# Will this change to a Trainium2 kernel pass its check?

The kernel runs 3 model parts in a row (unet, mamba780, pythia1b) on the 8 cores of one Trainium2 chip. It is written with Tile and Bass and kept as a source tree under src/, which a build step joins into one file. The check builds it, runs it in the instruction-level simulator with the race detector on, and compares the outputs with a reference. The source before the change passes.

## The change

~~~diff
--- a/src/mamba/conv.py
+++ b/src/mamba/conv.py
@@ -1,16 +1,17 @@
 from src.common.kernel import ACT, ALU
 TAPS = (3, 4, 0, 1, 2)
 LEFT = 8
+PLACE = (1, 2, 0, 3, 4)
 def pad(k):
     k.dve.memset(k.sb["uS"][:, :, 0:LEFT], 0.0).then_inc(k.sem("mc.dv"), 1)
 def scale(k, x):
     v = k.dve
     v.wait_ge(k.sem("mn.dv"), 2)
-    v.wait_ge(k.sem("mj.pe"), 2 + x)
+    v.wait_ge(k.sem("mj.pe"), 2 + PLACE[x])
     v.tensor_tensor(k.sb["uS"][:, x, LEFT : LEFT + 384], k.ps[1 + x][:, 0:384], k.sb["Rb"][:], ALU.mult).then_inc(k.sem("mc.dv"), 1)
 def taps(k, x):
     pe, s = k.pe, k.sb
-    pe.wait_ge(k.sem("mc.dv"), 2 + x)
+    pe.wait_ge(k.sem("mc.dv"), 2 + PLACE[x])
     for j in range(4):
         at = LEFT - 3 + j
         mm = pe.matmul(k.ps[1 + x][:, 0:384], s["dg"][:, 4 * TAPS[x] + j], s["uS"][:, x, at : at + 384], start=(j == 0), stop=(j == 3))
--- a/src/mamba/decay.py
+++ b/src/mamba/decay.py
@@ -21,6 +21,10 @@
     v.wait_ge(dv, 3)
     na = s["na"][:].unsqueeze(1).to_broadcast([128, 3, 6])
     v.scalar_tensor_tensor(blocks(s["da"][:]), blocks(s["dt"][:]), -1.0, na, ALU.mult, ALU.mult).then_inc(dv, 1)
+    v.wait_ge(dv, 4)
+    v.tensor_copy(s["dah"][:], s["da"][:]).then_inc(dv, 1)
+    v.wait_ge(dv, 5)
+    v.tensor_tensor(s["dal"][:], s["da"][:], s["dah"][:], ALU.subtract).then_inc(dv, 1)
 def cumulate(k, bank):
     s, pe, v, a, dv, ac = k.sb, k.pe, k.dve, k.act, k.sem("md.dv"), k.sem("md.ac")
     pe.wait_ge(dv, 4)
@@ -29,28 +33,28 @@
     v.wait_ge(k.sem("md.pe"), 1)
     v.tensor_scalar(s["nrl"][:], bank[:, 0:18], -1.0, None, ALU.mult).then_inc(dv, 1)
     v.tensor_copy(s["tot"][:], bank[:, 18:36]).then_inc(dv, 1)
-    v.wait_ge(dv, 6)
+    v.wait_ge(dv, 8)
     v.tensor_tensor(s["de"][:], s["tot"][:], s["nrl"][:], ALU.add).then_inc(dv, 1)
-    a.wait_ge(dv, 7)
+    a.wait_ge(dv, 9)
     a.activation(s["er"][:], s["nrl"][:], ACT.Exp, scale=-1.0).then_inc(ac, 1)
     a.activation(s["de"][:], s["de"][:], ACT.Exp).then_inc(ac, 1)
     a.activation(s["et"][:], s["tot"][:], ACT.Exp).then_inc(ac, 1)
-def fades(k, ring):
+def fades(k, g, bank):
     s, pe, a, fp, fa = k.sb, k.pe, k.act, k.sem("mf.pe"), k.sem("mf.ac")
-    for g in range(5):
-        n = 4 if g < 4 else 2
-        bank = ring[g % 2]
-        if g == 0:
-            pe.wait_ge(k.sem("md.dv"), 7)
-        elif g >= 2:
-            pe.wait_ge(fa, 4 * (g - 1))
-        pe.matmul(bank[:, 0 : 128 * n], s["eye_bf"][:], s["mask4"][:, 0 : 128 * n], start=True, stop=False)
-        for i in range(n):
-            q = 4 * g + i
-            mm = pe.matmul(bank[:, 128 * i : 128 * i + 128], s["da"][:, q : q + 1].to_broadcast([128, 128]), s["tri"][:], start=False, stop=(i == n - 1))
-        mm.then_inc(fp, 1)
-        a.wait_ge(fp, g + 1)
-        for i in range(n):
-            q = 4 * g + i
-            a.activation(s["E"][:, q], bank[:, 128 * i : 128 * i + 128], ACT.Exp, bias=s["nrl"][:, q : q + 1]).then_inc(fa, 1)
+    n = 4 if g < 4 else 2
+    if g == 0:
+        pe.wait_ge(k.sem("md.dv"), 9)
+    elif g >= 2:
+        pe.wait_ge(fa, 4 * (g - 1))
+    pe.matmul(bank[:, 0 : 128 * n], s["eye_bf"][:], s["mask4"][:, 0 : 128 * n], start=True, stop=False)
+    for i in range(n):
+        q = 4 * g + i
+        for term in ("dah", "dal"):
+            mm = pe.matmul(bank[:, 128 * i : 128 * i + 128], s[term][:, q : q + 1].to_broadcast([128, 128]), s["tri_bf"][:], start=False,
+                           stop=(i == n - 1 and term == "dal"))
+    mm.then_inc(fp, 1)
+    a.wait_ge(fp, g + 1)
+    for i in range(n):
+        q = 4 * g + i
+        a.activation(s["E"][:, q], bank[:, 128 * i : 128 * i + 128], ACT.Exp, bias=s["nrl"][:, q : q + 1]).then_inc(fa, 1)
 
--- a/src/mamba/gate.py
+++ b/src/mamba/gate.py
@@ -5,7 +5,7 @@
     k.act.activation(k.sb["sz"][:, c], bank[:, 0:MINE], ACT.Silu, scale=k.sb["rst"][:, c : c + 1]).then_inc(k.sem("mg.ac"), 1)
 def gate(k, c, bank):
     s, v, a = k.sb, k.dve, k.act
-    v.wait_ge(k.sem("ms.pe"), 8 - c)
+    v.wait_ge(k.sem("ms.pe"), 10 - 2 * c)
     v.wait_ge(k.sem("mg.ac"), 3 - c)
     y = bank[:, 0:MINE]
     if c:
@@ -26,17 +26,19 @@
         mm = pe.transpose(b[:, 128 * m : 128 * m + 128], s["mg"][:, c, 128 * m : 128 * m + 128], s["eye_bf"][:])
     mm.then_inc(k.sem("mg.pe"), 1)
     v.wait_ge(k.sem("mg.pe"), n)
-    for lo, hi in ((104, 128), (0, 104)) if c == 2 else ((0, 128),):
-        gain = s["gcol"][:, 14:17].unsqueeze(2).to_broadcast([128, 3, hi - lo])
-        src = b[:, 0:384].rearrange("p (m t) -> p m t", m=3)[:, :, lo:hi]
-        v.tensor_tensor(s["gT"][:, :, 128 * c + lo : 128 * c + hi], src, gain, ALU.mult).then_inc(k.sem("mg.t"), 1)
+    src = b[:, 0:384].rearrange("p (m t) -> p m t", m=3)
+    gain = s["gcol"][:, 14:17].unsqueeze(2)
+    if c == 2:
+        v.tensor_tensor(s["gT24"][:], src[:, :, 104:128], gain.to_broadcast([128, 3, 24]), ALU.mult).then_inc(k.sem("mg.t"), 1)
+    v.tensor_tensor(s["gT"][:, :, 128 * c : 128 * c + 128], src, gain.to_broadcast([128, 3, 128]), ALU.mult).then_inc(k.sem("mg.t"), 1)
 def send24(k):
     s, p = k.sb, k.pool
     how = dict(remote_sem=k.sem("mg.r24"), local_sem=k.sem("mg.l"))
     p.wait_ge(k.sem("mg.sq"), 1)
     p.remote_dma_broadcast_einops(s["ssg24"][:].unsqueeze(2), s["ssq"][104:128, 2:3], repeat="R p i -> S p R i", **how)
     p.wait_ge(k.sem("mg.t"), 1)
-    p.remote_dma_broadcast_einops(s["G24"][:], s["gT"][:, :, 360:384], repeat="R p m t -> S p (R m) t", **how)
+    dst = s["G24"][:].rearrange("p (r m) t -> p r (m t)", r=8)
+    p.remote_dma_broadcast_einops(dst, s["gT24"][:].rearrange("p m t -> p (m t)"), repeat="R p f -> S p R f", **how)
 def send(k):
     s, p = k.sb, k.pool
     how = dict(remote_sem=k.sem("mg.r"), local_sem=k.sem("mg.l"))
--- a/src/mamba/norm.py
+++ b/src/mamba/norm.py
@@ -2,17 +2,15 @@
 from src.common.kernel import ACT, ALU
 from src.mamba.config import CH, CHUNKS, EPS
 GATHER = 4
-SPLIT = (("mn.sqp", range(0, 2)), ("mn.sqd", range(2, 6)), ("mn.sqa", range(6, 10)))
+SPLIT = (("mn.sqd", range(0, 6)), ("mn.sqa", range(6, 10)))
 def squares(k):
     y, sq = k.sb["yT"], k.sb["sq"]
-    for eng in (k.pool, k.dve, k.act):
+    for eng in (k.dve, k.act):
         for piece, value in (("A", 48), ("F", 96), ("B", 48)):
             eng.wait_ge(arrival(k, GATHER, piece), value)
     for ch in SPLIT[0][1]:
-        k.pool.tensor_tensor(sq[:, ch], y[:, ch], y[:, ch], ALU.mult).then_inc(k.sem("mn.sqp"), 1)
+        k.dve.tensor_tensor(sq[:, ch], y[:, ch], y[:, ch], ALU.mult).then_inc(k.sem("mn.sqd"), 1)
     for ch in SPLIT[1][1]:
-        k.dve.tensor_tensor(sq[:, ch], y[:, ch], y[:, ch], ALU.mult).then_inc(k.sem("mn.sqd"), 1)
-    for ch in SPLIT[2][1]:
         k.act.activation(sq[:, ch], y[:, ch], ACT.Square).then_inc(k.sem("mn.sqa"), 1)
 def sums(k, bank):
     s, pe, v, tp, dv = k.sb, k.pe, k.dve, k.sem("mn.pe"), k.sem("mn.dv")
--- a/src/mamba/plan.py
+++ b/src/mamba/plan.py
@@ -6,6 +6,7 @@
 KC = CHUNKS + EXTRA
 PLAN = pack("CONST", 4096, [("tri", (P, 128), F32), ("ones_f", (P, 128), F32), ("mask4", (P, 512), BF), ("mask_f", (P, 512), F32)])
 PLAN += pack("MW", 0, [("win", (P, KC, WIDTH), BF)])
+PLAN += pack("CONST", 1632, [("tri_bf", (P, 128), BF), ("dah", (P, 18), BF), ("dal", (P, 18), BF)])
 PLAN += pack("MO", 0, [("wom", (P, 24, OUT), BF)])
 PLAN += pack("UG", 0, [("G", (P, 24, 384), BF)])
 PLAN += pack("UA", 6400, [
@@ -16,7 +17,7 @@
     ("link", (P, 384), BF), ("put2", (P, 2, 128), BF), ("y1a", (P, 3, OUT_A), BF), ("y1b", (P, 3, OUT_B), BF), ("xb", (P, 3, OUT_B), BF),
     ("G24", (P, 24, 24), BF), ("ssg24", (24, 8), F32), ("y24", (24, OUT), BF), ("x24", (24, OUT), BF)])
 PLAN += pack("MA", 0, [("sq", (P, CHUNKS, 384), BF)])
-PLAN += pack("MA", 0, [("sz", (P, 3, MINE), BF), ("mg", (P, 3, MINE), BF), ("gT", (P, 3, 384), BF), ("sqj", (P, MINE), BF)])
+PLAN += pack("MA", 0, [("sz", (P, 3, MINE), BF), ("mg", (P, 3, MINE), BF), ("gT", (P, 3, 384), BF), ("gT24", (P, 3, 24), BF), ("sqj", (P, MINE), BF)])
 PLAN += pack("MA", 7680, [("Rb", (P, 384), F32), ("uS", (P, 5, 392), BF), ("valT", (P, 3, 384), BF), ("putT", (P, 384), BF), ("getT", (P, 384), BF)])
 PLAN += pack("MA", 16992, [
     ("dg", (P, 20, 128), BF), ("dskip", (P, 3, 128), BF), ("mvrow", (17, 128), BF), ("trow", (4, 640), BF), ("brow3", (1, 18), BF),
--- a/src/mamba/prep.py
+++ b/src/mamba/prep.py
@@ -41,6 +41,7 @@
     v.memset(s["wcol"][:, 0:1], 2.0)
     v.memset(s["wcol"][0:96, 1:2], 2.0)
     v.memset(s["wcol"][0:16, 8:10], 2.0)
+    v.tensor_copy(s["tri_bf"][:], s["tri"][:])
     v.tensor_copy(s["sel"][:], s["selx"][:]).then_inc(dv, 1)
 def diagonals(k):
     s, v = k.sb, k.dve
--- a/src/mamba/ssd.py
+++ b/src/mamba/ssd.py
@@ -4,10 +4,24 @@
     return ap.rearrange("p (h e) -> p h e", h=HEADS)
 def over(col, c, n):
     return col[:, HEADS * c : HEADS * c + HEADS].unsqueeze(2).to_broadcast([128, HEADS, n])
+def link(k, bank):
+    s, pe, a, v = k.sb, k.pe, k.act, k.dve
+    pe.wait_ge(k.sem("mc.ac"), 2)
+    for c in range(3):
+        t = slice(128 * c, 128 * c + 128)
+        mm = pe.matmul(bank[:, t], s["putT"][:, t], s["getT"][:, t])
+    mm.then_inc(k.sem("ms.pe"), 1)
+    a.wait_ge(k.sem("ms.pe"), 1)
+    a.copy(s["link"][:], bank[:, 0:384]).then_inc(k.sem("ms.ac"), 1)
+    v.wait_ge(k.sem("ms.ac"), 1)
+    for c in range(3):
+        v.wait_ge(k.sem("mf.ac"), 6 * c + 6)
+        e = s["E"][:, 6 * c : 6 * c + 6]
+        v.tensor_tensor(e, e, s["link"][:, 128 * c : 128 * c + 128].unsqueeze(1).to_broadcast([128, HEADS, 128]), ALU.mult).then_inc(k.sem("ms.dv"), 1)
 def turn(k):
-    s, pe, sp, ac = k.sb, k.pe, k.sem("ms.pe"), k.sem("mc.ac")
+    s, pe, sp = k.sb, k.pe, k.sem("ms.pe")
     b4, b5, eye = k.ps[4][:].bitcast(BF), k.ps[5][:].bitcast(BF), s["eye_bf"]
-    pe.wait_ge(ac, 5)
+    pe.wait_ge(k.sem("mc.ac"), 5)
     for c in range(3):
         for m in range(3):
             dst = (b4[:, 512 * c : 512 * c + 384] if c < 2 else b5[:, 0:384])[:, 128 * m : 128 * m + 128]
@@ -17,36 +31,23 @@
     for c in range(2):
         mm = pe.transpose(b5[:, 512 + 128 * c : 640 + 128 * c], s["putT"][:, 128 * c : 128 * c + 128], eye[:])
     mm.then_inc(sp, 1)
-    for c in range(3):
-        t = slice(128 * c, 128 * c + 128)
-        mm = pe.matmul(k.ps[3][:, t], s["putT"][:, t], s["getT"][:, t])
-    mm.then_inc(sp, 1)
 def values(k):
-    s, v, a, sp, dv, ac = k.sb, k.dve, k.act, k.sem("ms.pe"), k.sem("ms.dv"), k.sem("ms.ac")
+    s, v, a, sp, dv = k.sb, k.dve, k.act, k.sem("ms.pe"), k.sem("ms.dv")
     b4, b5 = k.ps[4][:].bitcast(BF), k.ps[5][:].bitcast(BF)
-    v.wait_ge(k.sem("md.dv"), 3)
-    for c in range(3):
-        v.wait_ge(sp, 1 if c < 2 else 2)
-        src = b4[:, 512 * c : 512 * c + 384] if c < 2 else b5[:, 0:384]
-        v.tensor_tensor(heads(s["vald"][:, c]), heads(src), over(s["dt"], c, HEAD), ALU.mult).then_inc(dv, 1)
+    a.wait_ge(sp, 3)
+    a.copy(s["put2"][:].rearrange("p c n -> p (c n)"), b5[:, 512:768]).then_inc(k.sem("ms.ac"), 1)
+    v.wait_ge(sp, 2)
+    for c in range(2):
+        v.tensor_tensor(heads(s["vald"][:, c]), heads(b4[:, 512 * c : 512 * c + 384]), over(s["dt"], c, HEAD), ALU.mult).then_inc(dv, 1)
     v.wait_ge(k.sem("md.ac"), 7)
     for c in range(2):
-        v.wait_ge(dv, c + 1)
+        v.wait_ge(dv, 4 + c)
         v.tensor_tensor(heads(s["vald2"][:, c]), heads(s["vald"][:, c]), over(s["de"], c, HEAD), ALU.mult).then_inc(dv, 1)
-    a.wait_ge(sp, 3)
-    a.copy(s["link"][:], k.ps[3][:, 0:384]).then_inc(ac, 1)
-    a.wait_ge(dv, 3)
-    a.copy(s["put2"][:].rearrange("p c n -> p (c n)"), b5[:, 512:768]).then_inc(ac, 1)
-def mask(k, c):
-    s, v = k.sb, k.dve
-    v.wait_ge(k.sem("mf.ac"), 6 * c + 6)
-    v.wait_ge(k.sem("ms.ac"), 1)
-    e = s["E"][:, 6 * c : 6 * c + 6]
-    link = s["link"][:, 128 * c : 128 * c + 128].unsqueeze(1).to_broadcast([128, HEADS, 128])
-    v.tensor_tensor(e, e, link, ALU.mult).then_inc(k.sem("ms.dv"), 1)
+    v.wait_ge(k.sem("ms.ac"), 2)
+    v.tensor_tensor(heads(s["vald"][:, 2]), heads(b5[:, 0:384]), over(s["dt"], 2, HEAD), ALU.mult).then_inc(dv, 1)
 def states(k, bank1, bank2):
     s, pe, v, sp, dv = k.sb, k.pe, k.dve, k.sem("ms.pe"), k.sem("ms.dv")
-    pe.wait_ge(dv, 5)
+    pe.wait_ge(dv, 7)
     pe.wait_ge(k.sem("ms.ac"), 2)
     for c, bank in enumerate((bank1, bank2)):
         pe.matmul(bank[:, 0:MINE], s["put2"][:, c], s["vald2"][:, c]).then_inc(sp, 1)
@@ -58,17 +59,20 @@
     v.tensor_tensor(s["S2"][:], s["Rb"][:], bank2[:, 0:MINE], ALU.add).then_inc(dv, 1)
 def inside(k, c, bank):
     s, pe = k.sb, k.pe
-    pe.wait_ge(k.sem("ms.dv"), 8 - c)
+    pe.wait_ge(k.sem("ms.dv"), 8)
     for m in range(3):
         pe.matmul(bank[:, 128 * m : 128 * m + 128], s["valT"][:, m, 128 * c : 128 * c + 128], s["dskip"][:, m], start=(m == 0), stop=False, skip_group_check=True)
     for h in range(HEADS):
         mm = pe.matmul(bank[:, HEAD * h : HEAD * h + HEAD], s["E"][:, 6 * c + h], s["vald"][:, c, HEAD * h : HEAD * h + HEAD],
                        start=False, stop=(h == HEADS - 1), skip_group_check=True)
     mm.then_inc(k.sem("ms.pe"), 1)
+def carried_pe(k, c, bank):
+    k.pe.wait_ge(k.sem("ms.dv"), 11)
+    k.pe.matmul(bank[:, 0:MINE], k.sb["getT"][:, 128 * c : 128 * c + 128], k.sb["S2" if c == 2 else "S1"][:]).then_inc(k.sem("ms.pe"), 1)
+def carried_dve(k, c, bank):
+    k.dve.wait_ge(k.sem("ms.pe"), 11 - 2 * c)
+    k.dve.tensor_tensor(heads(k.sb["ysum"][:, c - 1]), heads(bank[:, 0:MINE]), over(k.sb["er"], c, HEAD), ALU.mult).then_inc(k.sem("ms.dv"), 1)
 def carried(k, c, bank):
-    s, pe, v, n = k.sb, k.pe, k.dve, 3 - c
-    pe.wait_ge(k.sem("ms.dv"), 11)
-    pe.matmul(bank[:, 0:MINE], s["getT"][:, 128 * c : 128 * c + 128], s["S2" if c == 2 else "S1"][:]).then_inc(k.sem("ms.pe"), 1)
-    v.wait_ge(k.sem("ms.pe"), 8 + n)
-    v.tensor_tensor(heads(s["ysum"][:, c - 1]), heads(bank[:, 0:MINE]), over(s["er"], c, HEAD), ALU.mult).then_inc(k.sem("ms.dv"), 1)
+    carried_pe(k, c, bank)
+    carried_dve(k, c, bank)
 
--- a/src/schedule.py
+++ b/src/schedule.py
@@ -52,54 +52,62 @@
     proj.begin(k)
     got = output.send_rows(k, y0)
     proj.dt(k, b[0])
+    proj.channels(k, b[3], 384)
+    norm.sums(k, b[7])
     for x in range(2):
         proj.channels(k, b[1 + x], 768 + 128 * x)
-    norm.sums(k, b[7])
-    proj.channels(k, b[3], 384)
     norm.spread(k, b[6])
     decay.steps(k, b[0])
     m_conv.pad(k)
+    m_conv.scale(k, 2)
+    decay.cumulate(k, b[0])
     for x in range(2):
         m_conv.scale(k, x)
-    decay.cumulate(k, b[0])
-    for m in (1, 2):
+    for g, m in ((0, 1), (1, 2)):
+        decay.fades(k, g, (b[7], b[0])[g % 2])
         proj.channels(k, b[3 + m], 384 + 128 * m)
-    for x in (2, 3, 4):
+    for x in (3, 4):
         m_conv.scale(k, x)
-    decay.fades(k, (b[7], b[0]))
+    for g, tiles in ((2, (0, 1)), (3, (2,)), (4, (3, 4))):
+        decay.fades(k, g, (b[7], b[0])[g % 2])
+        for x in tiles:
+            m_conv.taps(k, x)
     load_table(k, SILU)
     for x in range(5):
-        m_conv.taps(k, x)
         m_conv.activate(k, x)
-    for i, bank, sem, value in ((2, b[6], "mn.dv", 2), (1, b[1], "mc.ac", 1), (0, b[2], "mc.ac", 2)):
-        proj.gate(k, bank, i, sem, value)
-    k.pe.wait_ge(k.sem("mf.ac"), 18)
-    m_output.residual24(k, b[7])
-    m_output.residual(k, b[0])
+    proj.gate(k, b[6], 2, "mn.dv", 2)
+    ssd.link(k, b[7])
+    ssd.turn(k)
+    proj.gate(k, b[1], 1, "mc.ac", 1)
+    m_output.residual24(k, b[0])
+    m_output.residual(k, b[3])
     k.sp.wait_ge(k.sem("mo.xp"), 1)
-    stream.issue(k, pythia.L_PO, pythia.last(k))
-    ssd.turn(k)
+    weights = pythia.last(k)
     ssd.values(k)
-    for c in (2, 1, 0):
-        ssd.mask(k, c)
+    proj.gate(k, b[2], 0, "mc.ac", 2)
+    stream.issue(k, pythia.L_PO, weights[0:2])
+    gate.silu(k, 2, b[6])
     ssd.states(k, b[7], b[0])
-    for i, bank in ((2, b[6]), (1, b[1]), (0, b[2])):
+    for i, bank in ((1, b[1]), (0, b[2])):
         gate.silu(k, i, bank)
     ssd.inside(k, 2, b[4])
     ssd.carried(k, 2, b[7])
     gate.gate(k, 2, b[4])
     ssd.inside(k, 1, b[5])
-    ssd.carried(k, 1, b[0])
+    ssd.carried_pe(k, 1, b[0])
     ssd.inside(k, 0, b[3])
     gate.turn(k, 2, b[6])
+    ssd.carried_dve(k, 1, b[0])
     gate.send24(k)
     for c, bank, out in ((1, b[5], b[1]), (0, b[3], b[2])):
         gate.gate(k, c, bank)
         gate.turn(k, c, out)
-    gate.send(k)
     k.pe.wait_ge(k.sem("mg.out"), 1)
     m_output.last24(k, b[4])
     m_output.hand_over(k)
+    gate.send(k)
+    k.sp.wait_ge(k.sem("mo.r"), 32)
+    stream.issue(k, pythia.L_DN1, weights[2:])
     k.sp.wait_ge(k.sem("un.own"), 16)
     on_rank0_wait(k, "un.rows", got)
 def pythia_layer(k, y1):
~~~

## Review

The change reorders the mamba layer, adds tiles tri_bf, dah, dal and gT24, and renumbers semaphore waits. Which helpers surround the changed block of src/schedule.py from line 52 on?

~~~text
$ cat -n src/schedule.py | sed -n '1,80p'
1	from src.common import arena, stream
2	from src.common.exchange import PIECES, arrival, on_rank0_wait, sends_done
3	from src.common.kernel import BF
4	from src.common.tables import EXP, GELU, SILU, load_table
5	from src.mamba import conv as m_conv, decay, gate, norm, output as m_output, plan as mamba, prep, proj, ssd
6	from src.pythia import attention as p_attention, ffn, norm as p_norm, output as p_output, plan as pythia, prep as p_prep, qkv as p_qkv
7	from src.unet import attention, conv, load, output, plan as unet
8	def after_gather(k, n):
9	    k.sp.wait_ge(arrival(k, n, "B"), 16 * (n // 2 + 1))
10	def unet_layer(k):
11	    load.dmas(k)
12	    weights = unet.loads(k)
13	    stream.issue(k, 0, weights[0 : unet.L_Q])
14	    load.turn(k)
15	    prep.columns_begin(k)
16	    conv.block1(k)
17	    load.vectors(k)
18	    prep.dmas(k)
19	    p_prep.dmas(k)
20	    conv.convolve1(k)
21	    after_gather(k, 0)
22	    stream.issue(k, unet.L_Q, weights[unet.L_Q :])
23	    stream.issue(k, pythia.L_KP, pythia.early(k))
24	    conv.block2(k)
25	    prep.columns(k, k.ps[7])
26	    prep.diagonals(k)
27	    k.pe.wait_ge(k.sem("un.h"), 2)
28	    p_prep.columns(k, k.ps[1])
29	    after_gather(k, 1)
30	    stream.issue(k, mamba.FIRST, mamba.loads(k))
31	    conv.convolve2(k)
32	    conv.block3(k)
33	    prep.gains(k, range(0, 5))
34	    k.pe.wait_ge(k.sem("pp.dv"), 1)
35	    p_prep.keys(k, (k.ps[0], k.ps[1]))
36	    k.pe.wait_ge(k.sem("pk.ac"), 6)
37	    after_gather(k, 2)
38	    stream.issue(k, mamba.L_O, mamba.output_loads(k))
39	    stream.issue(k, pythia.L_Q, pythia.resident(k))
40	    attention.run(k)
41	    conv.send(k, 3, "gB", 256)
42	    prep.gains(k, range(5, 10))
43	    prep.repeats(k)
44	    output.project(k)
45	def mamba_layer(k, y0):
46	    b = k.ps
47	    after_gather(k, 4)
48	    stream.issue(k, pythia.L_UP0, pythia.up(k, 0))
49	    stream.issue(k, pythia.L_UP1, pythia.up(k, 1))
50	    output.turn_rows(k)
51	    norm.squares(k)
52	    proj.begin(k)
53	    got = output.send_rows(k, y0)
54	    proj.dt(k, b[0])
55	    for x in range(2):
56	        proj.channels(k, b[1 + x], 768 + 128 * x)
57	    norm.sums(k, b[7])
58	    proj.channels(k, b[3], 384)
59	    norm.spread(k, b[6])
60	    decay.steps(k, b[0])
61	    m_conv.pad(k)
62	    for x in range(2):
63	        m_conv.scale(k, x)
64	    decay.cumulate(k, b[0])
65	    for m in (1, 2):
66	        proj.channels(k, b[3 + m], 384 + 128 * m)
67	    for x in (2, 3, 4):
68	        m_conv.scale(k, x)
69	    decay.fades(k, (b[7], b[0]))
70	    load_table(k, SILU)
71	    for x in range(5):
72	        m_conv.taps(k, x)
73	        m_conv.activate(k, x)
74	    for i, bank, sem, value in ((2, b[6], "mn.dv", 2), (1, b[1], "mc.ac", 1), (0, b[2], "mc.ac", 2)):
75	        proj.gate(k, bank, i, sem, value)
76	    k.pe.wait_ge(k.sem("mf.ac"), 18)
77	    m_output.residual24(k, b[7])
78	    m_output.residual(k, b[0])
79	    k.sp.wait_ge(k.sem("mo.xp"), 1)
80	    stream.issue(k, pythia.L_PO, pythia.last(k))
~~~

The change adds four tiles to src/mamba/plan.py. Which tiles lie beside tri_bf, dah, dal and gT24?

~~~text
$ cat -n src/mamba/plan.py | sed -n '1,60p'
1	from concourse import bass
2	from src.common.arena import pack
3	from src.common.kernel import BF, F32, P
4	from src.mamba.config import BC, CHUNKS, DT, EXTRA, MINE, OUT, OUT_A, OUT_B, U, WIDTH, Z
5	from src.unet.plan import LOADS as UNET_LOADS
6	KC = CHUNKS + EXTRA
7	PLAN = pack("CONST", 4096, [("tri", (P, 128), F32), ("ones_f", (P, 128), F32), ("mask4", (P, 512), BF), ("mask_f", (P, 512), F32)])
8	PLAN += pack("MW", 0, [("win", (P, KC, WIDTH), BF)])
9	PLAN += pack("MO", 0, [("wom", (P, 24, OUT), BF)])
10	PLAN += pack("UG", 0, [("G", (P, 24, 384), BF)])
11	PLAN += pack("UA", 6400, [
12	    ("E", (P, 18, 128), BF), ("vald", (P, 3, MINE), BF), ("vald2", (P, 2, MINE), BF), ("S1", (P, MINE), BF), ("S2", (P, MINE), BF),
13	    ("ysum", (P, 2, MINE), F32)])
14	PLAN += pack("UA", 19456, [("wcol", (P, 10), BF), ("sel", (P, 4, OUT_B), BF)])
15	PLAN += pack("UG", 18432, [
16	    ("link", (P, 384), BF), ("put2", (P, 2, 128), BF), ("y1a", (P, 3, OUT_A), BF), ("y1b", (P, 3, OUT_B), BF), ("xb", (P, 3, OUT_B), BF),
17	    ("G24", (P, 24, 24), BF), ("ssg24", (24, 8), F32), ("y24", (24, OUT), BF), ("x24", (24, OUT), BF)])
18	PLAN += pack("MA", 0, [("sq", (P, CHUNKS, 384), BF)])
19	PLAN += pack("MA", 0, [("sz", (P, 3, MINE), BF), ("mg", (P, 3, MINE), BF), ("gT", (P, 3, 384), BF), ("sqj", (P, MINE), BF)])
20	PLAN += pack("MA", 7680, [("Rb", (P, 384), F32), ("uS", (P, 5, 392), BF), ("valT", (P, 3, 384), BF), ("putT", (P, 384), BF), ("getT", (P, 384), BF)])
21	PLAN += pack("MA", 16992, [
22	    ("dg", (P, 20, 128), BF), ("dskip", (P, 3, 128), BF), ("mvrow", (17, 128), BF), ("trow", (4, 640), BF), ("brow3", (1, 18), BF),
23	    ("gcol", (P, 17), F32), ("tapc", (P, 20), F32), ("b18", (P, 18), F32), ("skc", (P, 3), F32), ("rst", (P, 3), F32),
24	    ("dx", (P, 18), F32), ("dl", (P, 18), F32), ("dt", (P, 18), F32), ("da", (P, 18), F32), ("na", (P, 6), F32), ("nrl", (P, 18), F32),
25	    ("tot", (P, 18), F32), ("er", (P, 18), F32), ("de", (P, 18), F32), ("et", (P, 18), F32), ("ssq", (P, 3), F32),
26	    ("ssg", (P, 8, 3), F32), ("rs", (P, 3), F32), ("rs24", (24, 1), F32), ("selx", (P, 4, OUT_B), F32)])
27	EARLY = UNET_LOADS
28	FIRST = EARLY + 1
29	L_Z, L_ZX, L_U, L_UX, L_BC, L_BCX, L_DT, L_DTX, L_O = range(FIRST, FIRST + 9)
30	LOADS = FIRST + 9
31	def _rows(dst, src):
32	    by = src.rearrange("(r q) n -> r q n", q=160)
33	    return [(dst[:, 0:8], src.rearrange("(r q) n -> q r n", q=160)[0:128])] + [(dst[:, 8 + h], by[:, 128 + h : 160 : 2]) for h in range(2)]
34	def _extra(dst, src):
35	    last = src[1408:1440].rearrange("(c h) n -> c h n", h=2)
36	    return [(dst[:, 10], src[1280:1408]), (dst[0:96, 11], src[1440:1536]), (dst[0:16, 12:14], last)]
37	def loads(k):
38	    win, w = k.sb["win"], {x: k.ins[f"mamba780_w_{x}"] for x in ("z", "u", "dt")}
39	    mine = w["u"][:, bass.ds(k.rank(k.sp) * MINE, MINE)]
40	    out = []
41	    for at, n, src in ((Z, MINE, w["z"]), (U, MINE, mine), (BC, 256, w["u"][:, 3072:3328]), (DT, 6, w["dt"])):
42	        out += [_rows(win[:, :, at : at + n], src[0:1280]), _extra(win[:, :, at : at + n], src)]
43	    return out
44	def output_loads(k):
45	    w, rank = k.sb["wom"], k.rank(k.sp)
46	    by = k.ins["mamba780_w_o"].rearrange("(k p) n -> p k n", p=128)
47	    a, b = by[:, :, bass.ds(rank * OUT_A, OUT_A)], by[:, :, bass.ds(rank * OUT_B + 1280, OUT_B)]
48	    return [[(w[:, 0:12, 0:OUT_A], a[:, 0:12]), (w[:, 12:24, 0:OUT_A], a[:, 12:24]), (w[:, :, OUT_A:OUT], b)]]
49	def vectors(k):
50	    s, ins = k.sb, {x: k.ins[f"mamba780_{x}"] for x in ("g_a", "taps", "dt_bias", "a_log", "skip", "g_o")}
51	    g, r = ins["g_a"], s["mvrow"]
52	    by = g[0:1280].rearrange("(r q) -> r q", q=160)
53	    out = [(r[0:8, :], by[:, 0:128], False)]
54	    out += [(r[8 + h : 9 + h, :].rearrange("o (r c) -> o r c", r=8), by[:, 128 + h : 160 : 2].unsqueeze(0), True) for h in range(2)]
55	    out += [(r[10:11, :], g[1280:1408].unsqueeze(0), False), (r[11:12, 0:96], g[1440:1536].unsqueeze(0), False)]
56	    out += [(r[12 + h : 13 + h, 0:16], g[1408 + h : 1440 : 2].unsqueeze(0), True) for h in range(2)]
57	    out += [(r[14:17, :], ins["g_o"].rearrange("(m p) -> m p", p=128), False)]
58	    mine = ins["taps"][:, bass.ds(k.rank(k.act) * MINE, MINE)]
59	    out += [(s["trow"][:, 0:384], mine, False), (s["trow"][:, 384:640], ins["taps"][:, 3072:3328], False)]
60	    return out + [(s["brow3"][:, 6 * i : 6 * i + 6], ins[x].unsqueeze(0), False) for i, x in enumerate(("dt_bias", "a_log", "skip"))]
~~~

src/mamba/plan.py line 19 packs sz, mg, gT and sqj from MA 0 and line 20 starts Rb at MA 7680; the change inserts gT24 before sqj and adds tri_bf at CONST 1632. How does pack align and place tiles?

~~~text
$ cat -n src/common/arena.py | sed -n '1,35p'
1	from contextlib import contextmanager
2	from src.common.kernel import BF, F32, P
3	BASE, END = 16512, 229344
4	SIZES = dict(CONST=8192, UW=33280, UG=23040, UA=19968, MO=9216, PK=49152, MA=27648, MW=28928, YT=7680, SPARE=5600)
5	START, _at = {}, BASE
6	for _name, _size in SIZES.items():
7	    START[_name] = _at
8	    _at += _size
9	assert _at <= END, _at
10	def pack(region, byte, tensors):
11	    rows = []
12	    for name, shape, dtype in tensors:
13	        size = 2 if dtype == BF else 4
14	        for n in shape[1:]:
15	            size *= n
16	        rows.append((name, shape, dtype, region, byte))
17	        byte += (size + 31) // 32 * 32
18	    assert byte <= SIZES[region], (region, name, byte)
19	    return rows
20	def place(k, plan):
21	    for name, shape, dtype, region, byte in plan:
22	        k.sb[name] = k.nc.alloc_sbuf_tensor_at(name, list(shape), dtype, offset=START[region] + byte)
23	def banks(k):
24	    for i in range(8):
25	        k.ps[i] = k.nc.alloc_psum_tensor(f"bank{i}", [P, 512], F32)
26	@contextmanager
27	def section(k, name, dram=()):
28	    k.sb.touched, k.ps.touched, done = frozenset(), frozenset(), {}
29	    with k.tc.tile_critical(name=name, done=done):
30	        yield
31	        fins = {k.sem(f"{name}.{e}"): eng for e, eng in (("pe", k.pe), ("act", k.act), ("dve", k.dve), ("pool", k.pool), ("sp", k.sp))}
32	        tiles = [t[:] for t in (*(k.sb[n] for n in sorted(k.sb.touched)), *(k.ps[i] for i in sorted(k.ps.touched)), *dram)]
33	        for fin, eng in fins.items():
34	            eng.nop().then_inc(fin, 1)
35	            done[(fin, 1)] = tiles
~~~

The change adds link, removes mask and alters turn, values, states, inside and carried in src/mamba/ssd.py. Which waits and increments of ms.pe, ms.dv and ms.ac does the file hold before the change?

~~~text
$ cat -n src/mamba/ssd.py | sed -n '1,73p'
1	from src.common.kernel import ALU, BF
2	from src.mamba.config import HEAD, HEADS, MINE
3	def heads(ap):
4	    return ap.rearrange("p (h e) -> p h e", h=HEADS)
5	def over(col, c, n):
6	    return col[:, HEADS * c : HEADS * c + HEADS].unsqueeze(2).to_broadcast([128, HEADS, n])
7	def turn(k):
8	    s, pe, sp, ac = k.sb, k.pe, k.sem("ms.pe"), k.sem("mc.ac")
9	    b4, b5, eye = k.ps[4][:].bitcast(BF), k.ps[5][:].bitcast(BF), s["eye_bf"]
10	    pe.wait_ge(ac, 5)
11	    for c in range(3):
12	        for m in range(3):
13	            dst = (b4[:, 512 * c : 512 * c + 384] if c < 2 else b5[:, 0:384])[:, 128 * m : 128 * m + 128]
14	            mm = pe.transpose(dst, s["valT"][:, m, 128 * c : 128 * c + 128], eye[:])
15	        if c == 1:
16	            mm.then_inc(sp, 1)
17	    for c in range(2):
18	        mm = pe.transpose(b5[:, 512 + 128 * c : 640 + 128 * c], s["putT"][:, 128 * c : 128 * c + 128], eye[:])
19	    mm.then_inc(sp, 1)
20	    for c in range(3):
21	        t = slice(128 * c, 128 * c + 128)
22	        mm = pe.matmul(k.ps[3][:, t], s["putT"][:, t], s["getT"][:, t])
23	    mm.then_inc(sp, 1)
24	def values(k):
25	    s, v, a, sp, dv, ac = k.sb, k.dve, k.act, k.sem("ms.pe"), k.sem("ms.dv"), k.sem("ms.ac")
26	    b4, b5 = k.ps[4][:].bitcast(BF), k.ps[5][:].bitcast(BF)
27	    v.wait_ge(k.sem("md.dv"), 3)
28	    for c in range(3):
29	        v.wait_ge(sp, 1 if c < 2 else 2)
30	        src = b4[:, 512 * c : 512 * c + 384] if c < 2 else b5[:, 0:384]
31	        v.tensor_tensor(heads(s["vald"][:, c]), heads(src), over(s["dt"], c, HEAD), ALU.mult).then_inc(dv, 1)
32	    v.wait_ge(k.sem("md.ac"), 7)
33	    for c in range(2):
34	        v.wait_ge(dv, c + 1)
35	        v.tensor_tensor(heads(s["vald2"][:, c]), heads(s["vald"][:, c]), over(s["de"], c, HEAD), ALU.mult).then_inc(dv, 1)
36	    a.wait_ge(sp, 3)
37	    a.copy(s["link"][:], k.ps[3][:, 0:384]).then_inc(ac, 1)
38	    a.wait_ge(dv, 3)
39	    a.copy(s["put2"][:].rearrange("p c n -> p (c n)"), b5[:, 512:768]).then_inc(ac, 1)
40	def mask(k, c):
41	    s, v = k.sb, k.dve
42	    v.wait_ge(k.sem("mf.ac"), 6 * c + 6)
43	    v.wait_ge(k.sem("ms.ac"), 1)
44	    e = s["E"][:, 6 * c : 6 * c + 6]
45	    link = s["link"][:, 128 * c : 128 * c + 128].unsqueeze(1).to_broadcast([128, HEADS, 128])
46	    v.tensor_tensor(e, e, link, ALU.mult).then_inc(k.sem("ms.dv"), 1)
47	def states(k, bank1, bank2):
48	    s, pe, v, sp, dv = k.sb, k.pe, k.dve, k.sem("ms.pe"), k.sem("ms.dv")
49	    pe.wait_ge(dv, 5)
50	    pe.wait_ge(k.sem("ms.ac"), 2)
51	    for c, bank in enumerate((bank1, bank2)):
52	        pe.matmul(bank[:, 0:MINE], s["put2"][:, c], s["vald2"][:, c]).then_inc(sp, 1)
53	    v.wait_ge(sp, 4)
54	    v.tensor_copy(s["S1"][:], bank1[:, 0:MINE]).then_inc(dv, 1)
55	    v.tensor_tensor(heads(s["Rb"][:]), heads(bank1[:, 0:MINE]), over(s["et"], 1, HEAD), ALU.mult).then_inc(dv, 1)
56	    v.wait_ge(sp, 5)
57	    v.wait_ge(dv, 10)
58	    v.tensor_tensor(s["S2"][:], s["Rb"][:], bank2[:, 0:MINE], ALU.add).then_inc(dv, 1)
59	def inside(k, c, bank):
60	    s, pe = k.sb, k.pe
61	    pe.wait_ge(k.sem("ms.dv"), 8 - c)
62	    for m in range(3):
63	        pe.matmul(bank[:, 128 * m : 128 * m + 128], s["valT"][:, m, 128 * c : 128 * c + 128], s["dskip"][:, m], start=(m == 0), stop=False, skip_group_check=True)
64	    for h in range(HEADS):
65	        mm = pe.matmul(bank[:, HEAD * h : HEAD * h + HEAD], s["E"][:, 6 * c + h], s["vald"][:, c, HEAD * h : HEAD * h + HEAD],
66	                       start=False, stop=(h == HEADS - 1), skip_group_check=True)
67	    mm.then_inc(k.sem("ms.pe"), 1)
68	def carried(k, c, bank):
69	    s, pe, v, n = k.sb, k.pe, k.dve, 3 - c
70	    pe.wait_ge(k.sem("ms.dv"), 11)
71	    pe.matmul(bank[:, 0:MINE], s["getT"][:, 128 * c : 128 * c + 128], s["S2" if c == 2 else "S1"][:]).then_inc(k.sem("ms.pe"), 1)
72	    v.wait_ge(k.sem("ms.pe"), 8 + n)
73	    v.tensor_tensor(heads(s["ysum"][:, c - 1]), heads(bank[:, 0:MINE]), over(s["er"], c, HEAD), ALU.mult).then_inc(k.sem("ms.dv"), 1)
~~~

The change alters the waits of gate, moves the 24-row send to a tile of its own and drops the split multiply in src/mamba/gate.py. Which engine writes sqj and gT, and which counts does each wait use?

~~~text
$ cat -n src/mamba/gate.py | sed -n '1,46p'
1	from src.common.kernel import ACT, ALU, BF
2	from src.mamba.config import MINE
3	def silu(k, c, bank):
4	    k.act.wait_ge(k.sem("mj.pe"), 9 - c)
5	    k.act.activation(k.sb["sz"][:, c], bank[:, 0:MINE], ACT.Silu, scale=k.sb["rst"][:, c : c + 1]).then_inc(k.sem("mg.ac"), 1)
6	def gate(k, c, bank):
7	    s, v, a = k.sb, k.dve, k.act
8	    v.wait_ge(k.sem("ms.pe"), 8 - c)
9	    v.wait_ge(k.sem("mg.ac"), 3 - c)
10	    y = bank[:, 0:MINE]
11	    if c:
12	        v.wait_ge(k.sem("ms.dv"), 14 - c)
13	        v.tensor_tensor(s["ysum"][:, c - 1], y, s["ysum"][:, c - 1], ALU.add).then_inc(k.sem("mg.dv"), 1)
14	        v.wait_ge(k.sem("mg.dv"), 3 - c)
15	        y = s["ysum"][:, c - 1]
16	    v.tensor_tensor(s["mg"][:, c], y, s["sz"][:, c], ALU.mult).then_inc(k.sem("mg.out"), 1)
17	    a.wait_ge(k.sem("mg.out"), 3 - c)
18	    if c < 2:
19	        a.wait_ge(k.sem("mg.sq"), 2 - c)
20	    a.activation(s["sqj"][:], s["mg"][:, c], ACT.Square, accum_out=s["ssq"][:, c : c + 1]).then_inc(k.sem("mg.sq"), 1)
21	def turn(k, c, bank):
22	    s, pe, v, n = k.sb, k.pe, k.dve, 3 - c
23	    b = bank[:].bitcast(BF)
24	    pe.wait_ge(k.sem("mg.out"), n)
25	    for m in range(3):
26	        mm = pe.transpose(b[:, 128 * m : 128 * m + 128], s["mg"][:, c, 128 * m : 128 * m + 128], s["eye_bf"][:])
27	    mm.then_inc(k.sem("mg.pe"), 1)
28	    v.wait_ge(k.sem("mg.pe"), n)
29	    for lo, hi in ((104, 128), (0, 104)) if c == 2 else ((0, 128),):
30	        gain = s["gcol"][:, 14:17].unsqueeze(2).to_broadcast([128, 3, hi - lo])
31	        src = b[:, 0:384].rearrange("p (m t) -> p m t", m=3)[:, :, lo:hi]
32	        v.tensor_tensor(s["gT"][:, :, 128 * c + lo : 128 * c + hi], src, gain, ALU.mult).then_inc(k.sem("mg.t"), 1)
33	def send24(k):
34	    s, p = k.sb, k.pool
35	    how = dict(remote_sem=k.sem("mg.r24"), local_sem=k.sem("mg.l"))
36	    p.wait_ge(k.sem("mg.sq"), 1)
37	    p.remote_dma_broadcast_einops(s["ssg24"][:].unsqueeze(2), s["ssq"][104:128, 2:3], repeat="R p i -> S p R i", **how)
38	    p.wait_ge(k.sem("mg.t"), 1)
39	    p.remote_dma_broadcast_einops(s["G24"][:], s["gT"][:, :, 360:384], repeat="R p m t -> S p (R m) t", **how)
40	def send(k):
41	    s, p = k.sb, k.pool
42	    how = dict(remote_sem=k.sem("mg.r"), local_sem=k.sem("mg.l"))
43	    p.wait_ge(k.sem("mg.t"), 4)
44	    p.wait_ge(k.sem("mg.sq"), 3)
45	    p.remote_dma_broadcast_einops(s["ssg"][:], s["ssq"][:], repeat="R p i -> S p R i", **how)
46	    p.remote_dma_broadcast_einops(s["G"][:], s["gT"][:], repeat="R p m t -> S p (R m) t", **how)
~~~

The change places output.residual24 and residual on other banks and ahead of the third proj.gate, and leaves last24 on b[4]. What do the functions of src/mamba/output.py wait for, and which banks, semaphores and tiles do they touch?

~~~text
$ cat -n src/mamba/output.py | sed -n '1,75p'
1	from src.common.exchange import to_rank0
2	from src.common.kernel import ALU, AXIS, BF
3	from src.common.stream import RING, TURN, ring
4	from src.mamba.config import EPS, INNER, OUT, OUT_A, OUT_B
5	from src.mamba.plan import L_O
6	PICK = (0, 1, 8, 9)
7	def residual(k, bank):
8	    s, pe = k.sb, k.pe
9	    for c in range(3):
10	        for i, ch in enumerate(PICK):
11	            mm = pe.matmul(bank[:, OUT_B * c : OUT_B * c + OUT_B], s["yT"][:, ch, 128 * c : 128 * c + 128], s["sel"][:, i], start=(i == 0), stop=(i == 3))
12	    mm.then_inc(k.sem("mo.xp"), 1)
13	    k.dve.wait_ge(k.sem("mo.xp"), 1)
14	    k.dve.tensor_copy(s["xb"][:].rearrange("p c n -> p (c n)"), bank[:, 0 : 3 * OUT_B]).then_inc(k.sem("mo.x"), 1)
15	def residual24(k, bank):
16	    s, pe, b, eye = k.sb, k.pe, bank[:].bitcast(BF), k.sb["eye_bf"]
17	    pe.transpose(b[0:24, 0:128], s["x0"][:, 360:384], eye[:])
18	    pe.transpose(b[0:24, 128:160], s["x1"][64:96, 104:128], eye[64:96, 64:96])
19	    for i, ch in enumerate(PICK):
20	        mm = pe.matmul(bank[0:24, 128 : 128 + OUT_B], s["yT"][:, ch, 360:384], s["sel"][:, i], start=(i == 0), stop=(i == 3))
21	    mm.then_inc(k.sem("mo.pe24"), 1)
22	    v = k.dve
23	    v.wait_ge(k.sem("mo.pe24"), 1)
24	    v.tensor_copy(s["x24"][:, 0:OUT_A], b[0:24, 0:OUT_A])
25	    v.tensor_copy(s["x24"][:, OUT_A:OUT], bank[0:24, 128 : 128 + OUT_B]).then_inc(k.sem("mo.dv24"), 1)
26	def scale(k, out, sums, dv, value, pool):
27	    v = k.dve
28	    v.tensor_reduce(out, sums, AXIS.X, ALU.add).then_inc(dv, 1)
29	    v.wait_ge(dv, value - 1)
30	    v.tensor_scalar(out, out, 1.0 / INNER, EPS, ALU.mult, ALU.add).then_inc(dv, 1)
31	    k.pool.wait_ge(dv, value)
32	    k.pool.tensor_tensor(out, out, k.sb["neghalf"][0 : out.shape[0], 0:1], ALU.pow).then_inc(pool, 1)
33	def last24(k, bank):
34	    s, pe, v = k.sb, k.pe, k.dve
35	    pe.wait_ge(ring(k, L_O), TURN * (L_O // RING + 1))
36	    pe.wait_ge(k.sem("mg.r24"), 32)
37	    for kk in range(24):
38	        mm = pe.matmul(bank[0:24, 0:OUT], s["G24"][:, kk], s["wom"][:, kk], start=(kk == 0), stop=(kk == 23))
39	    mm.then_inc(k.sem("mo.pe24"), 1)
40	    v.wait_ge(k.sem("mg.r24"), 32)
41	    scale(k, s["rs24"][:], s["ssg24"][:], k.sem("mo.dv24"), 3, k.sem("mo.pool24"))
42	    v.wait_ge(k.sem("mo.pool24"), 1)
43	    v.wait_ge(k.sem("mo.pe24"), 2)
44	    v.scalar_tensor_tensor(s["y24"][:], bank[0:24, 0:OUT], s["rs24"][:], s["x24"][:], ALU.mult, ALU.add).then_inc(k.sem("mo.dv24"), 1)
45	def hand_over(k):
46	    p, x, y = k.pool, k.sb["xrow"], k.sb["y24"]
47	    p.wait_ge(k.sem("mo.dv24"), 4)
48	    how = dict(remote_sem=k.sem("mo.r"), local_sem=k.sem("mg.l"), repeat="R p c -> S p (R c)")
49	    p.remote_dma_broadcast_einops(x[:, 0 : 8 * OUT_A], y[:, 0:OUT_A], **how)
50	    p.remote_dma_broadcast_einops(x[:, 8 * OUT_A :], y[:, OUT_A:OUT], **how)
51	def project(k, c, bank):
52	    s, pe, v, n = k.sb, k.pe, k.dve, 3 - c
53	    pe.wait_ge(k.sem("mg.r"), 32)
54	    for kk in range(24):
55	        mm = pe.matmul(bank[:, 0:OUT], s["G"][:, kk, 128 * c : 128 * c + 128], s["wom"][:, kk], start=(kk == 0), stop=(kk == 23))
56	    mm.then_inc(k.sem("mo.pe"), 1)
57	    v.wait_ge(k.sem("mg.r"), 32)
58	    rs = s["rs"][:, c : c + 1]
59	    scale(k, rs, s["ssg"][:, :, c], k.sem("mo.dv"), 2 * n, k.sem("mo.pool"))
60	    v.wait_ge(k.sem("mo.x"), 1)
61	    v.wait_ge(k.sem("mo.pool"), n)
62	    v.wait_ge(k.sem("mo.pe"), n)
63	    v.scalar_tensor_tensor(s["y1a"][:, c], bank[:, 0:OUT_A], rs, s["xt"][:, c], ALU.mult, ALU.add)
64	    v.scalar_tensor_tensor(s["y1b"][:, c], bank[:, OUT_A:OUT], rs, s["xb"][:, c], ALU.mult, ALU.add).then_inc(k.sem("mo.y"), 1)
65	def rows(k, dram):
66	    a, b = k.sb["y1a"][:], k.sb["y1b"][:]
67	    out = dram.rearrange("(i p) c -> p i c", p=128)
68	    first = 8 * OUT_A
69	    def moves(r):
70	        return [(out[:, :, OUT_A * r : OUT_A * r + OUT_A], a), (out[:, :, first + OUT_B * r : first + OUT_B * r + OUT_B], b)]
71	    k.pool.wait_ge(k.sem("mo.y"), 3)
72	    k.sp.wait_ge(k.sem("mo.y"), 3)
73	    for dst, src in moves(0):
74	        k.sp.dma_start(out=dst, in_=src).then_inc(k.sem("mo.own"), 16)
75	    return to_rank0(k, moves, "mo.rows")
~~~

The change reorders the proj.channels calls and the proj.gate calls among other work. Which semaphores, banks and waits do the functions of src/mamba/proj.py use?

~~~text
$ cat -n src/mamba/proj.py | sed -n '1,23p'
1	from src.common.exchange import arrival
2	from src.mamba.config import CHUNKS, DT, MINE, WIDTH, Z
3	from src.mamba.norm import GATHER
4	def begin(k):
5	    for piece, value in (("A", 48), ("F", 96), ("B", 48)):
6	        k.pe.wait_ge(arrival(k, GATHER, piece), value)
7	    k.pe.wait_ge(k.sem("mp.w"), 14)
8	    k.pe.wait_ge(k.sem("un.y"), 4)
9	def dt(k, bank):
10	    s, pe = k.sb, k.pe
11	    for i in range(3):
12	        for ch in range(CHUNKS):
13	            mm = pe.matmul(bank[:, 6 * i : 6 * i + 6], s["yT"][:, ch, 128 * i : 128 * i + 128], s["win"][:, ch, DT:WIDTH], start=(ch == 0), stop=(ch == 9))
14	    mm.then_inc(k.sem("mj.pe"), 1)
15	def channels(k, bank, first):
16	    for ch in range(CHUNKS):
17	        mm = k.pe.matmul(bank[:, 0:384], k.sb["win"][:, ch, first : first + 128], k.sb["yT"][:, ch], start=(ch == 0), stop=(ch == 9))
18	    mm.then_inc(k.sem("mj.pe"), 1)
19	def gate(k, bank, i, sem, value):
20	    k.pe.wait_ge(k.sem(sem), value)
21	    for ch in range(CHUNKS):
22	        mm = k.pe.matmul(bank[:, 0:384], k.sb["yT"][:, ch, 128 * i : 128 * i + 128], k.sb["win"][:, ch, Z : Z + MINE], start=(ch == 0), stop=(ch == 9))
23	    mm.then_inc(k.sem("mj.pe"), 1)
~~~

The counts printed so far fit the new order: mj.pe 2 to 6 with PLACE, ms.pe 6 to 10 and ms.dv 8 to 13. Hazards open: weights[0:2] are issued on sp after mo.xp while proj.gate(0) now reads win and yT after residual on PE; sqj at MA 7072 now reaches past 7680 into Rb; tri_bf at CONST 1632. Where do the pythia loads lie?

~~~text
$ cat -n src/pythia/plan.py | sed -n '1,38p'
1	from src.common.arena import pack
2	from src.common.kernel import BF, F32, P
3	from src.mamba.plan import EARLY, LOADS as MAMBA_LOADS
4	from src.pythia.config import CHUNKS, HEAD, NROWS, OWN, TOK, UP
5	PLAN = pack("PK", 0, [("kT", (P, 2, TOK, 128), BF), ("pwq", (P, CHUNKS, HEAD), BF), ("pwk", (P, CHUNKS, HEAD), BF), ("pwv", (P, CHUNKS, HEAD), BF),
6	                      ("vp", (P, TOK, HEAD), BF)])
7	PLAN += pack("MA", 0, [("kp", (P, TOK, HEAD), BF)])
8	PLAN += pack("UW", 0, [("wup", (P, CHUNKS, 128 * UP), BF)])
9	PLAN += [("wdown", (P, UP, 2048), BF, "MW", 0), ("pwo", (P, 2, 2048), BF, "MW", 32768)]
10	PLAN += pack("SPARE", 4352, [("prow", (NROWS, 128), BF), ("bvrow", (1, HEAD), BF), ("pcol", (P, NROWS), F32), ("rot", (64, 64), BF)])
11	PLAN += pack("UA", 2560, [("xrow", (TOK, 128 * OWN), BF)])
12	PLAN += pack("UA", 6400, [
13	    ("xh", (TOK, 128 * OWN), BF), ("xhT", (P, OWN, TOK), BF), ("xT", (P, CHUNKS, TOK), BF), ("ha", (P, CHUNKS, TOK), BF), ("hm", (P, CHUNKS, TOK), BF),
14	    ("pt1", (P, CHUNKS, TOK), F32), ("pt2", (P, CHUNKS, TOK), F32), ("qk", (P, 2, 2, TOK), BF), ("prod", (P, 2, TOK), F32), ("vn", (TOK, HEAD), BF),
15	    ("sS", (P, TOK), F32), ("pe1", (TOK, 129), F32), ("pn", (TOK, 130), BF), ("pT", (P, TOK), BF), ("dg24", (TOK, TOK), BF), ("mixT", (P, 2, TOK), BF),
16	    ("upb", (P, UP, TOK), F32), ("hid", (P, UP, TOK), BF), ("eye8", (P, 128), BF)])
17	PLAN += pack("MA", 7680, [("rv", (P, 8, 2 * TOK), F32), ("y2row", (TOK, 2048), BF), ("po", (P, CHUNKS, TOK), F32), ("ysl", (P, 2, TOK), F32),
18	                          ("y2s", (TOK, HEAD), BF), ("lnst", (TOK, 24), F32), ("lnmv", (TOK, 2), F32), ("lnr", (TOK, 1), F32), ("smx", (TOK, 4), F32)])
19	L_KP = EARLY
20	L_Q, L_K, L_V, L_VP, L_UP0, L_UP1, L_PO, L_DN0, L_DN1 = range(MAMBA_LOADS, MAMBA_LOADS + 9)
21	def _thirds(dst, src, cuts):
22	    return [(dst[:, a:b], src[:, a:b]) for a, b in zip(cuts, cuts[1:])]
23	def _rows(x):
24	    return x.rearrange("(k p) n -> p k n", p=128)
25	def early(k):
26	    past = k.ins["pythia1b_k_past"].rearrange("b o s e -> s (b o) e")
27	    return [_thirds(k.sb["kp"], past, (0, 8, 16, 24))]
28	def resident(k):
29	    out = [_thirds(k.sb[f"pw{x}"], _rows(k.ins[f"pythia1b_w_{x}"]), (0, 6, 11, 16)) for x in "qkv"]
30	    return out + [_thirds(k.sb["vp"], k.ins["pythia1b_v_past"].rearrange("b o s e -> s (b o) e"), (0, 8, 16, 24))]
31	def up(k, half):
32	    cuts = (0, 3, 6, 8) if half == 0 else (8, 11, 14, 16)
33	    return [_thirds(k.sb["wup"], _rows(k.ins["pythia1b_w_up"]), cuts)]
34	def last(k):
35	    o, dn = _rows(k.ins["pythia1b_w_o"]), _rows(k.ins["pythia1b_w_down"])
36	    w = k.sb["pwo"]
37	    out = [[(w[:, 0], o[:, 0]), (w[:, 1, 0:1024], o[:, 1, 0:1024]), (w[:, 1, 1024:2048], o[:, 1, 1024:2048])]]
38	    return out + [_thirds(k.sb["wdown"], dn, cuts) for cuts in ((0, 2, 3, 4), (4, 6, 7, 8))]
~~~

The change cuts the list of pythia.last at index 2. How does stream.issue number its ring semaphores, and does it wait before it issues a load?

~~~text
$ cat -n src/common/stream.py | sed -n '1,11p'
1	RING = 8
2	TURN = 48
3	def ring(k, i):
4	    return k.sem(f"w{i % RING}")
5	def issue(k, first, loads):
6	    for i, parts in enumerate(loads, first):
7	        assert len(parts) == 3
8	        if i >= RING:
9	            k.sp.wait_ge(ring(k, i), TURN * (i // RING))
10	        for dst, src in parts:
11	            k.sp.dma_start(out=dst, in_=src).then_inc(ring(k, i), 16)
~~~

For the CONST hazard: which unet tiles lie at CONST 1632 to 2016, and what are their sizes?

~~~text
$ cat -n src/unet/plan.py | sed -n '1,75p'
1	from concourse import bass
2	from src.common.kernel import BF, F32, P
3	from src.unet.config import CHUNKS, MINE, PITCH
4	PLAN = [
5	    ("eye", (P, 128), F32, "CONST", 0),
6	    ("groups", (P, 512), BF, "CONST", 512),
7	    ("groups_f", (P, 512), F32, "UA", 14944),
8	    ("eye_bf", (P, 128), BF, "CONST", 2560),
9	    ("ones_bf", (P, 128), BF, "CONST", 2816),
10	    ("wc1", (P, CHUNKS, 3, MINE), BF, "UW", 0),
11	    ("wc2", (P, CHUNKS, 3, MINE), BF, "UW", 9600),
12	    ("wq", (P, CHUNKS, 192), BF, "UW", 19200),
13	    ("wk", (P, CHUNKS, 192), BF, "UW", 23040),
14	    ("wv", (P, CHUNKS, MINE), BF, "UW", 26880),
15	    ("wo", (P, CHUNKS, MINE), BF, "UW", 30080),
16	    ("gA", (P, CHUNKS, PITCH), BF, "UG", 0),
17	    ("gB", (P, CHUNKS, PITCH), BF, "UG", 11520),
18	    ("xt", (P, 4, MINE), BF, "UA", 0),
19	    ("x0", (P, 512), BF, "UA", 1280),
20	    ("x1", (P, 128), BF, "UA", 2304),
21	    ("xn0", (P, 512), F32, "UA", 2560),
22	    ("xn1", (P, 128), F32, "UA", 4608),
23	    ("h0", (P, 512), BF, "UA", 5120),
24	    ("h1", (P, 128), BF, "UA", 6144),
25	    ("vrow", (16, MINE), BF, "UA", 6400),
26	    ("vrow4", (16, 128), BF, "UA", 6720),
27	    ("vec", (P, 11, 2), F32, "UA", 6976),
28	    ("gn_st", (P, 12), F32, "UA", 7072),
29	    ("gn_mv", (P, 4), F32, "UA", 7136),
30	    ("gn_gm", (P, 4), F32, "UA", 7168),
31	    ("gn_hi", (P, 4), BF, "CONST", 1536),
32	    ("gn_lo", (P, 4), BF, "CONST", 1568),
33	    ("gn_ms", (P, 2), F32, "CONST", 1600),
34	    ("gn_sc", (P, 2), F32, "UA", 7200),
35	    ("gn_bi", (P, 2), F32, "UA", 7232),
36	    ("brow", (4, 128), BF, "UA", 7264),
37	    ("brv", (1, MINE), BF, "UA", 7520),
38	    ("bcol", (P, 4), F32, "UA", 7840),
39	    ("bvb", (P, MINE), F32, "UA", 7872),
40	    ("q0", (P, 512), BF, "UA", 8512),
41	    ("k0", (P, 512), BF, "UA", 9536),
42	    ("qs", (P, 256), BF, "UA", 10560),
43	    ("ks", (P, 512), BF, "UA", 11072),
44	    ("v0", (P, 4, MINE), BF, "UA", 12096),
45	    ("negm", (P, 3, 4), BF, "UA", 13376),
46	    ("mrow", (P, 512), BF, "UA", 13408),
47	    ("mrowc", (P, 256), BF, "UA", 14432),
48	    ("rec0", (P, 512), F32, "UA", 14944),
49	    ("rec1", (P, 128), F32, "UA", 16992),
50	    ("inv64", (P, 128), BF, "CONST", 3072),
51	    ("neghalf", (P, 128), F32, "CONST", 3456),
52	    ("pt", (P, 2, 4, 512), BF, "UG", 0),
53	    ("ptc", (P, 4, 512), BF, "MA", 12288),
54	    ("yT", (P, CHUNKS, 384), BF, "YT", 0),
55	]
56	L_C1, L_C2, L_Q, L_QS, L_K, L_KS, L_V, L_VS, L_O = 0, 3, 6, 7, 8, 9, 10, 11, 12
57	LOADS = 13
58	def _rows(dst, src):
59	    by = src.rearrange("(r q) n -> r q n", q=160)
60	    return [(dst[:, 0:8], src.rearrange("(r q) n -> q r n", q=160)[0:128])] + [(dst[:, 8 + h], by[:, 128 + h : 160 : 2]) for h in range(2)]
61	def loads(k):
62	    s, w = k.sb, {x: k.ins[f"unet_w_{x}"] for x in ("c1", "c2", "q", "k", "v", "o")}
63	    odd = k.rank(k.sp) % 2
64	    out = [_rows(s[f"w{c}"][:, :, j], w[c][j]) for c in ("c1", "c2") for j in range(3)]
65	    for x in "qk":
66	        out.append(_rows(s[f"w{x}"][:, :, 0:128], w[x][:, bass.ds(odd * 192, 128)]))
67	        out.append(_rows(s[f"w{x}"][:, :, 128:192], w[x][:, 128:192]))
68	    out.append(_rows(s["wv"][:, :, 0:128], w["v"][:, bass.ds(odd * 192, 128)]))
69	    out.append(_rows(s["wv"][:, :, 128:160], w["v"][:, bass.ds(odd * 32 + 128, 32)]))
70	    by = w["o"].rearrange("(k q) n -> q k n", q=320)
71	    last = w["o"].rearrange("(k q) n -> k q n", q=320)[:, 128:192].rearrange("k (x h) n -> k x (h n)", h=2)
72	    wo = s["wo"]
73	    out.append([(wo[:, 0:8:2], by[0:128]), (wo[:, 1:8:2], by[192:320]), (wo[:, 8:10].rearrange("p h n -> p (h n)"), last)])
74	    assert len(out) == LOADS
75	    return out
~~~

src/pythia/plan.py line 9 puts wdown at MW 0 and pwo at MW 32768, while src/mamba/plan.py line 8 has win at MW 0; issue in src/common/stream.py waits on sp for the older ring load. mo.xp comes from residual, and the change puts proj.gate(0) after it on PE. Who else increments or waits for mo.xp, and what waits does sp hold over the whole of src/?

~~~text
$ grep -rnE 'mo\.xp|sp\.wait_ge|mo\.r"|sqp|"mg\.l"|mg\.r24|md\.dv' src
src/mamba/norm.py:5:SPLIT = (("mn.sqp", range(0, 2)), ("mn.sqd", range(2, 6)), ("mn.sqa", range(6, 10)))
src/mamba/norm.py:12:        k.pool.tensor_tensor(sq[:, ch], y[:, ch], y[:, ch], ALU.mult).then_inc(k.sem("mn.sqp"), 1)
src/mamba/output.py:12:    mm.then_inc(k.sem("mo.xp"), 1)
src/mamba/output.py:13:    k.dve.wait_ge(k.sem("mo.xp"), 1)
src/mamba/output.py:36:    pe.wait_ge(k.sem("mg.r24"), 32)
src/mamba/output.py:40:    v.wait_ge(k.sem("mg.r24"), 32)
src/mamba/output.py:48:    how = dict(remote_sem=k.sem("mo.r"), local_sem=k.sem("mg.l"), repeat="R p c -> S p (R c)")
src/mamba/output.py:72:    k.sp.wait_ge(k.sem("mo.y"), 3)
src/mamba/decay.py:5:    s, v, a, dv, ac = k.sb, k.dve, k.act, k.sem("md.dv"), k.sem("md.ac")
src/mamba/decay.py:25:    s, pe, v, a, dv, ac = k.sb, k.pe, k.dve, k.act, k.sem("md.dv"), k.sem("md.ac")
src/mamba/decay.py:44:            pe.wait_ge(k.sem("md.dv"), 7)
src/mamba/gate.py:35:    how = dict(remote_sem=k.sem("mg.r24"), local_sem=k.sem("mg.l"))
src/mamba/gate.py:42:    how = dict(remote_sem=k.sem("mg.r"), local_sem=k.sem("mg.l"))
src/mamba/ssd.py:27:    v.wait_ge(k.sem("md.dv"), 3)
src/pythia/norm.py:5:    v.wait_ge(k.sem("mo.r"), 32)
src/pythia/norm.py:19:    for src, bank, sem, value in (("xrow", bank_x, "mo.r", 32), ("xh", bank_h, "pn.dv", 7)):
src/pythia/output.py:31:    p.remote_dma_broadcast_einops(s["rv"][:], s["po"][:].rearrange("p c t -> p (c t)"), remote_sem=k.sem("po.r"), local_sem=k.sem("mg.l"),
src/pythia/output.py:47:    p.remote_dma_broadcast_einops(s["y2row"][:], s["y2s"][:], remote_sem=k.sem("po.y"), local_sem=k.sem("mg.l"), repeat="R p c -> S p (R c)")
src/schedule.py:9:    k.sp.wait_ge(arrival(k, n, "B"), 16 * (n // 2 + 1))
src/schedule.py:79:    k.sp.wait_ge(k.sem("mo.xp"), 1)
src/schedule.py:103:    k.sp.wait_ge(k.sem("un.own"), 16)
src/schedule.py:127:    k.sp.wait_ge(k.sem("mo.own"), 32)
src/schedule.py:150:        k.pool.wait_ge(k.sem("mg.l"), 16 * 8)
src/common/stream.py:9:            k.sp.wait_ge(ring(k, i), TURN * (i // RING))
src/unet/output.py:39:    k.sp.wait_ge(y, 4)
~~~

On sp the changed block keeps mo.xp, incremented only in src/mamba/output.py line 12, ahead of weights[0:2]. For the tile sizes that decide the overlap of wdown and pwo with win and yT: what are WIDTH, Z, DT and CHUNKS in the config file of mamba?

~~~text
$ grep -rnE '^[A-Z].*=' src/mamba/config.py
1:POS, BLOCKS, CH, INNER, STATE = 384, 3, 1536, 3072, 128
2:HEADS, HEAD = 6, 64
3:MINE = HEADS * HEAD
4:OUT_A, OUT_B = 160, 32
5:OUT = OUT_A + OUT_B
6:CHUNKS = 10
7:EXTRA = 4
8:FOLD = ((0, 10, 128), (1, 11, 96), (8, 12, 16), (9, 13, 16))
9:Z, U, BC, DT, WIDTH = 0, 384, 768, 1024, 1030
10:EPS = 1e-5
11:MASK = -(2.0**100)
12:EIGHT = ("core_a", "core_b", "hbm")
13:SHARD = {f"mamba780_{x}": (None, EIGHT) for x in ("w_z", "w_dt")}
14:SHARD |= {f"mamba780_{x}": (EIGHT,) for x in ("dt_bias", "a_log", "skip", "g_o")}
~~~

The issue of weights[0:2] against proj.gate(0) stays unordered on the lines read. Does the run on the changed kernel report a data race there?

## Verdict

1. pythia/plan.py line 9 puts wdown at MW 0 and pwo at MW 32768. The first load of weights[0:2] fills pwo, the second wdown rows 0 to 3, MW 0 to 16384 (4 x 4096). win starts at MW 0 with 2060 bytes per chunk (1030 x 2), so chunks 0 to 7 share those bytes. YT begins 28928 bytes after MW, so pwo starts at YT 3840 (32768 - 28928), which is yT chunk 5 (5 x 768).
2. Before: schedule.py lines 74 to 80 put the three proj.gate calls on PE before residual, whose last matmul raises mo.xp; sp waited for it.
3. Now proj.gate(0) follows residual on PE and reads yT and win chunks 0 to 9. sp still waits for mo.xp 1; stream.issue adds waits for older loads only. Nothing orders the DMA writes after those reads: the race should fire.
4. Closed: mj.pe with PLACE, ms.pe 6 to 10 and ms.dv 8 to 13 match their increments. tri_bf, dah and dal end at CONST 2016, below eye_bf at 2560.
5. sqj now reaches MA 7840, over Rb; S2 reads Rb before mg.out on DVE. The second wdown part waits for mo.r 32, after last24.
6. Data race weighs most.

Forecast: data race.

## The check

~~~text
tile_stack_unet_mamba780_pythia1b.py: 34 modules, 1648 lines
E   concourse.bass_interp.WorkerRaceCondition: Worker process crashed during simulation: 1 (exit code 1), 2 (exit code 1), 3 (exit code 1), 4 (exit code 1), 5 (exit code 1), 6 (exit code 1), 7 (exit code 1), 8 (exit code 1)
E   Worker 1 raised bass_rust.RaceCondition: Single-core race (core 0)
E   WRITE(timed_kernel/pwo_215) without proper synchronization with prior op READ(timed_kernel/yT_143) which is PE instruction #943, but this WRITE is only synchronized with PE instructions through #937. The current op is SDMA packets on HWDGE queue of SP (qSPDynamicHW) engines 0,1,2,3,4,5,6,7,8,9,10,11,12,13,14,15 (#91 on engine 0).
E   Prior Instruction I-2226 :  PE Matmult out=[dt.float32@bank2_set:[[512, 128], [1, 384]]] in=[dt.bfloat16@timed_kernel/win_148_set+5150:[[14420, 128], [1, 384]], dt.bfloat16@timed_kernel/yT_143_set+1920:[[3840, 128], [1, 128]]] start_tensor_calc=False stop_tensor_calc=False tile_size=(128, 128) tile_position=(0, 0)  layer=timed_kernel
E   Current Instruction I-2232 :  SP DMACopy wait:S[w5]>=144 out=[dt.bfloat16@timed_kernel/pwo_215_set:[[4096, 128], [1, 2048]]] in=[dt.bfloat16@pythia1b_w_o_set:[[2048, 128], [1, 2048]]] queue=qSPDynamicHW mode=Copy oob_is_err=True cce_op=AluOpType.bypass single_packet=False ant_dge_precooked=True  update:S[w5]+=16 layer=timed_kernel
E   Prior READ AP: PhysicalAccessPattern(ap=[[3840, 128], [1, 128]], offset=1920, dtype=dt.bfloat16, dynamic_ap_info=None, memref='timed_kernel/yT_143', memsetref='timed_kernel/yT_143_set', shape_register=None, bass_ap=None)
E   Current WRITE AP: PhysicalAccessPattern(ap=[[4096, 128], [1, 2048]], offset=0, dtype=dt.bfloat16, dynamic_ap_info=None, memref='timed_kernel/pwo_215', memsetref='timed_kernel/pwo_215_set', shape_register=None, bass_ap=None)
E   Shadow view of prior READ:1313
E   Shadow view of current WRITE:1641
E   Prior Instruction Traceback:
E     File "test_sim_stack_unet_mamba780_pythia1b.py", line 1161, in test_tile_stack_unet_mamba780_pythia1b
E       _rtest()
E     File "test_sim_stack_unet_mamba780_pythia1b.py", line 867, in test_tile_stack_unet_mamba780_pythia1b
E       _ret = tile_stack_unet_mamba780_pythia1b_kernel(tc, ins, outs)
E     File "src/main.py:9, in tile_stack_unet_mamba780_pythia1b_kernel
E       schedule__run(common_kernel__Kernel(tc, ins, outs))
E     File "src/schedule.py:149, in schedule__run
E       schedule__mamba_layer(k, y0)
E     File "src/schedule.py:87, in schedule__mamba_layer
E       mamba_proj__gate(k, b[2], 0, "mc.ac", 2)
E     File "src/mamba/proj.py:22, in mamba_proj__gate
E       mm = k.pe.matmul(bank[:, 0:384], k.sb["yT"][:, ch, 128 * i : 128 * i + 128], k.sb["win"][:, ch, mamba_config__Z : mamba_config__Z + mamba_config__MINE], start=(ch == 0), stop=(ch == 9))
E   Current Instruction Traceback:
E     File "test_sim_stack_unet_mamba780_pythia1b.py", line 1161, in test_tile_stack_unet_mamba780_pythia1b
E       _rtest()
E     File "test_sim_stack_unet_mamba780_pythia1b.py", line 867, in test_tile_stack_unet_mamba780_pythia1b
E       _ret = tile_stack_unet_mamba780_pythia1b_kernel(tc, ins, outs)
E     File "src/main.py:9, in tile_stack_unet_mamba780_pythia1b_kernel
E       schedule__run(common_kernel__Kernel(tc, ins, outs))
E     File "src/schedule.py:149, in schedule__run
E       schedule__mamba_layer(k, y0)
E     File "src/schedule.py:88, in schedule__mamba_layer
E       common_stream__issue(k, pythia_plan__L_PO, weights[0:2])
E     File "src/common/stream.py:11, in common_stream__issue
E       k.sp.dma_start(out=dst, in_=src).then_inc(common_stream__ring(k, i), 16)
E   caused by RuntimeError: in instruction I-2232: OpDebugInfo(OpDebugInfoData { op_name: None, tensorizer_id: None, filename: Some("tile_stack_unet_mamba780_pythia1b.py"), lineno: Some(170), bass_funcname: Some("common_stream__issue"), kernel_name: Some("test_tile_stack_unet_mamba780_pythia1b:timed_kernel"), 
E   (The other workers' errors are in this exception's `raised`, and on stderr.)
1 failed
~~~

## Finding the cause

The run reports a data race: DMACopy I-2232 on sp writes pwo while Matmult I-2226 of proj.gate at schedule line 87 reads yT, with PE covered only through #937. On which lines do the sp wait, weights and the issue now stand relative to the third proj.gate?

~~~text
$ cat -n src/schedule.py | sed -n '45,114p'
45	def mamba_layer(k, y0):
46	    b = k.ps
47	    after_gather(k, 4)
48	    stream.issue(k, pythia.L_UP0, pythia.up(k, 0))
49	    stream.issue(k, pythia.L_UP1, pythia.up(k, 1))
50	    output.turn_rows(k)
51	    norm.squares(k)
52	    proj.begin(k)
53	    got = output.send_rows(k, y0)
54	    proj.dt(k, b[0])
55	    proj.channels(k, b[3], 384)
56	    norm.sums(k, b[7])
57	    for x in range(2):
58	        proj.channels(k, b[1 + x], 768 + 128 * x)
59	    norm.spread(k, b[6])
60	    decay.steps(k, b[0])
61	    m_conv.pad(k)
62	    m_conv.scale(k, 2)
63	    decay.cumulate(k, b[0])
64	    for x in range(2):
65	        m_conv.scale(k, x)
66	    for g, m in ((0, 1), (1, 2)):
67	        decay.fades(k, g, (b[7], b[0])[g % 2])
68	        proj.channels(k, b[3 + m], 384 + 128 * m)
69	    for x in (3, 4):
70	        m_conv.scale(k, x)
71	    for g, tiles in ((2, (0, 1)), (3, (2,)), (4, (3, 4))):
72	        decay.fades(k, g, (b[7], b[0])[g % 2])
73	        for x in tiles:
74	            m_conv.taps(k, x)
75	    load_table(k, SILU)
76	    for x in range(5):
77	        m_conv.activate(k, x)
78	    proj.gate(k, b[6], 2, "mn.dv", 2)
79	    ssd.link(k, b[7])
80	    ssd.turn(k)
81	    proj.gate(k, b[1], 1, "mc.ac", 1)
82	    m_output.residual24(k, b[0])
83	    m_output.residual(k, b[3])
84	    k.sp.wait_ge(k.sem("mo.xp"), 1)
85	    weights = pythia.last(k)
86	    ssd.values(k)
87	    proj.gate(k, b[2], 0, "mc.ac", 2)
88	    stream.issue(k, pythia.L_PO, weights[0:2])
89	    gate.silu(k, 2, b[6])
90	    ssd.states(k, b[7], b[0])
91	    for i, bank in ((1, b[1]), (0, b[2])):
92	        gate.silu(k, i, bank)
93	    ssd.inside(k, 2, b[4])
94	    ssd.carried(k, 2, b[7])
95	    gate.gate(k, 2, b[4])
96	    ssd.inside(k, 1, b[5])
97	    ssd.carried_pe(k, 1, b[0])
98	    ssd.inside(k, 0, b[3])
99	    gate.turn(k, 2, b[6])
100	    ssd.carried_dve(k, 1, b[0])
101	    gate.send24(k)
102	    for c, bank, out in ((1, b[5], b[1]), (0, b[3], b[2])):
103	        gate.gate(k, c, bank)
104	        gate.turn(k, c, out)
105	    k.pe.wait_ge(k.sem("mg.out"), 1)
106	    m_output.last24(k, b[4])
107	    m_output.hand_over(k)
108	    gate.send(k)
109	    k.sp.wait_ge(k.sem("mo.r"), 32)
110	    stream.issue(k, pythia.L_DN1, weights[2:])
111	    k.sp.wait_ge(k.sem("un.own"), 16)
112	    on_rank0_wait(k, "un.rows", got)
113	def pythia_layer(k, y1):
114	    b = k.ps
~~~

A wait on mj.pe could cover proj.gate(0); which lines of src/ increment mj.pe and which wait on it, so that the last count is known?

~~~text
$ grep -rnE 'mj\.pe|proj\.(dt|channels|gate)\(' src
src/mamba/proj.py:14:    mm.then_inc(k.sem("mj.pe"), 1)
src/mamba/proj.py:18:    mm.then_inc(k.sem("mj.pe"), 1)
src/mamba/proj.py:23:    mm.then_inc(k.sem("mj.pe"), 1)
src/mamba/decay.py:8:    v.wait_ge(k.sem("mj.pe"), 1)
src/mamba/gate.py:4:    k.act.wait_ge(k.sem("mj.pe"), 9 - c)
src/mamba/conv.py:10:    v.wait_ge(k.sem("mj.pe"), 2 + PLACE[x])
src/schedule.py:54:    proj.dt(k, b[0])
src/schedule.py:55:    proj.channels(k, b[3], 384)
src/schedule.py:58:        proj.channels(k, b[1 + x], 768 + 128 * x)
src/schedule.py:68:        proj.channels(k, b[3 + m], 384 + 128 * m)
src/schedule.py:78:    proj.gate(k, b[6], 2, "mn.dv", 2)
src/schedule.py:81:    proj.gate(k, b[1], 1, "mc.ac", 1)
src/schedule.py:87:    proj.gate(k, b[2], 0, "mc.ac", 2)
~~~

The sp wait on mo.xp stands at schedule line 84, before proj.gate(0) at line 87, and the issue at line 88; mj.pe is raised only at src/mamba/proj.py lines 14, 18 and 23 over all of src/. Calls at schedule lines 54 to 87 give 1 + 1 + 2 + 2 + 3 = 9 increments. Does a wait for mj.pe 9 before the issue cure the reported race?

The message names DMACopy I-2232 on the sp queue, which writes pwo for stream.issue at schedule line 88, and the earlier matmul I-2226 of proj.gate at line 87, which reads yT. pwo starts 3840 bytes into the YT region, so it shares bytes with yT chunks 5 to 9. The change put proj.gate(0) behind residual on PE, while sp still waits for mo.xp, which residual raises at output.py line 12 before proj.gate(0) runs. PE is thus covered only through #937, short of #943. The DMA's own wait on w5 for 144 counts older loads. The third proj.gate raises mj.pe to 9, so a wait of sp for that count would cover its reads; it also covers residual, which precedes it on PE.

~~~diff
--- a/src/schedule.py
+++ b/src/schedule.py
@@ -81,10 +81,10 @@
     proj.gate(k, b[1], 1, "mc.ac", 1)
     m_output.residual24(k, b[0])
     m_output.residual(k, b[3])
-    k.sp.wait_ge(k.sem("mo.xp"), 1)
     weights = pythia.last(k)
     ssd.values(k)
     proj.gate(k, b[2], 0, "mc.ac", 2)
+    k.sp.wait_ge(k.sem("mj.pe"), 9)
     stream.issue(k, pythia.L_PO, weights[0:2])
     gate.silu(k, 2, b[6])
     ssd.states(k, b[7], b[0])
~~~

The race on pwo and yT should go, and wdown rows 0 to 3 are ordered after the win reads of proj.gate(0) by the same wait. The check likely passes with matching outputs; the points not settled by reading are the limits of the gT24 broadcast and the accuracy of dah plus dal, both likely harmless.

~~~text
tile_stack_unet_mamba780_pythia1b.py: 34 modules, 1648 lines
Relative error of output 0 in the simulator: 2.764e-03
Relative error of output 1 in the simulator: 4.465e-03
Relative error of output 2 in the simulator: 5.294e-03
1 passed
~~~

The fix was run again with one part left out at a time (lines of the changed kernel):
- src/schedule.py:84: not needed, the check passes without it.
- src/schedule.py:88: needed, the last part left.

What is left of the fix, which passes:

~~~diff
--- a/src/schedule.py
+++ b/src/schedule.py
@@ -85,6 +85,7 @@
     weights = pythia.last(k)
     ssd.values(k)
     proj.gate(k, b[2], 0, "mc.ac", 2)
+    k.sp.wait_ge(k.sem("mj.pe"), 9)
     stream.issue(k, pythia.L_PO, weights[0:2])
     gate.silu(k, 2, b[6])
     ssd.states(k, b[7], b[0])
~~~

## Why

In src/schedule.py the change put proj.gate(0) after residual on PE, while the sp wait before the pwo load stayed on mo.xp, which residual raises; the ring wait in stream.issue counts older loads. pwo shares bytes with yT chunks 5 to 9, which proj.gate(0) reads. The check reported a RaceCondition: the write of pwo was synchronized with PE only through #937, the read of yT was #943. With mo.xp kept and a sp wait for mj.pe 9 added, a count reached at the last matmul of proj.gate(0), the check passed. The wdown load over win follows the same wait; the runs do not isolate it. In these versions the pwo load held behind a count raised by the last PE matmul reading yT, and raced behind one raised by an earlier matmul.

Read before the verdict: src/schedule.py:1-80, src/mamba/plan.py:1-60, src/common/arena.py:1-35, src/mamba/ssd.py:1-73, src/mamba/gate.py:1-46, src/mamba/output.py:1-75, src/mamba/proj.py:1-23, src/pythia/plan.py:1-38, src/common/stream.py:1-11, src/unet/plan.py:1-75.
